# Will this change to a Trainium2 kernel pass its check?

The kernel runs 3 model parts in a row (pythia, phi, minicpm) on the 8 cores of one Trainium2 chip. It is written with Tile and Bass and kept as a source tree under src/, which a build step joins into one file. The check builds it, runs it in the instruction-level simulator with the race detector on, and compares the outputs with a reference. The source before the change passes.

## The change

~~~diff
--- a/src/main.py
+++ b/src/main.py
@@ -16,10 +16,11 @@
     "phi.up pythia.last_stores pythia.end",
     "phi.qkv minicpm.hand minicpm.fetch pythia.stored",
     "minicpm.cache phi.down",
-    "phi.second minicpm.prepare",
+    "minicpm.more_cache phi.first minicpm.prepare",
+    "minicpm.last_cache phi.second",
     "minicpm.early phi.values",
-    "phi.third minicpm.turn phi.third minicpm.ask phi.third minicpm.ask phi.third",
-    "minicpm.keys phi.third minicpm.keys phi.third minicpm.keys minicpm.keys",
+    "phi.third minicpm.turn phi.third minicpm.ask phi.third minicpm.ask phi.third minicpm.ask phi.third",
+    "minicpm.keys phi.third minicpm.keys phi.third minicpm.keys phi.third",
     "phi.reopen minicpm.score",
     "minicpm.more phi.settled",
     "minicpm.context",
--- a/src/minicpm/config.py
+++ b/src/minicpm/config.py
@@ -21,8 +21,8 @@
 SCALE = 0.102062073
 WINDOW = 32
 Q = Chunks((0, 14), (14, 20))
-GATE_UP = Chunks((0, 3), (3, 7), (7, 10), (10, 13), (13, 17), (17, 20))
-GATE_UP_IN = ("keys", "score", "score", "more", "context", "context")
+GATE_UP = Chunks((0, 2), (2, 5), (5, 8), (8, 12), (12, 15), (15, 18), (18, 20))
+GATE_UP_IN = ("early", "keys", "keys", "score", "more", "context", "context")
 DOWN = Chunks((0, 2), (2, 4), (4, 5))
 ROW_GC = 0
 ROW_COS = ROW_GC + C
--- a/src/minicpm/front.py
+++ b/src/minicpm/front.py
@@ -5,7 +5,7 @@
 from src.minicpm.cache import early_latents, new_latent, new_latent_rows, rot_evacuations, rot_transposes
 from src.minicpm.config import B, BL, C, EPS, HE, HL, HQ, KV, Q, QW, ROT, ROW
 from src.minicpm.constants import fills, late_constants, new_latent_constants, rope_constants
-from src.minicpm.loads import gate_up, w_o, w_uv
+from src.minicpm.loads import gate_up
 def transpose_x(k):
     for half in range(2):
         out = k.whole16("x", half)[:, 0 : 10 * B].rearrange("p (t b) -> p t b", b=B)
@@ -71,7 +71,6 @@
     new_latent_constants(k)
     late_constants(k)
 def turn_x(k):
-    k.stream.run("minicpm_w_uv", [w_uv(k)])
     transpose_x(k)
     sum_of_squares(k)
 def rms_of_x(k):
@@ -81,6 +80,7 @@
     project_queries(k)
     rms_of_x(k)
     project_new_latent(k)
+    yield
     turn_queries(k)
     rms_to_columns(k)
     finish_new_latent(k)
@@ -90,10 +90,9 @@
     absorb_w_uk(k)
     send_queries(k)
 def keys(k):
-    k.stream.run("minicpm_w_o", [w_o(k), *gate_up(k, "keys")])
+    k.stream.run("minicpm_gate_up", gate_up(k, "keys"))
     rot_transposes(k, 0)
     rot_evacuations(k, 0, "va")
-    yield
     early_latents(k, 0)
     new_latent_rows(k)
     yield
--- a/src/minicpm/layer.py
+++ b/src/minicpm/layer.py
@@ -4,7 +4,7 @@
 from src.minicpm.attention import context_stage, more, score
 from src.minicpm.ffn import ffn
 from src.minicpm.front import ask, keys, prepare, turn_x
-from src.minicpm.loads import cache as cache_loads, query_weights, rope_keys_of_all, vectors, w_q
+from src.minicpm.loads import cache as cache_loads, gate_up, query_weights, rope_keys_of_all, vectors, w_o, w_q, w_uv
 from src.minicpm.mix import mix, x2
 def hand(k):
     k.stream.run("minicpm_queries", query_weights(k))
@@ -12,15 +12,20 @@
     k.stream.run("minicpm_vectors", [*vectors(k), *w_q(k, 1)])
 def cache(k):
     k.stream.run("minicpm_cache", cache_loads(k, 0, 1))
+def more_cache(k):
+    k.stream.run("minicpm_more_cache", [*rope_keys_of_all(k), *cache_loads(k, 2)])
+def last_cache(k):
+    k.stream.run("minicpm_last_cache", [*cache_loads(k, 3), w_uv(k)])
 def early(k):
-    k.stream.run("minicpm_early", [*rope_keys_of_all(k), *cache_loads(k, 2, 3)], k.xch.triggers[-1])
+    k.stream.run("minicpm_early", [w_o(k), *gate_up(k, "early")])
 class MiniCPM(Layer):
     NAME = "minicpm"
     TILES, BANKS, SHARDS, WARM = plan.TILES, plan.BANKS, config.SHARDS, config.WARM
     ASK_FLOWS, FLOWS, LAST_FLOWS = config.ASK_FLOWS, config.FLOWS, config.LAST_FLOWS
     STAGES = {
-        "hand": hand, "fetch": fetch, "cache": cache, "prepare": prepare, "early": early, "turn": turn_x, "ask": ask,
-        "keys": keys, "score": score, "more": more, "context": context_stage, "mix": mix, "x2": x2, "ffn": ffn,
+        "hand": hand, "fetch": fetch, "cache": cache, "more_cache": more_cache, "prepare": prepare,
+        "last_cache": last_cache, "early": early, "turn": turn_x, "ask": ask, "keys": keys, "score": score,
+        "more": more, "context": context_stage, "mix": mix, "x2": x2, "ffn": ffn,
     }
     def start(self):
         self.banks = [self.bank("whole", [P, BANK], at=n) for n in range(8)]
--- a/src/minicpm/plan.py
+++ b/src/minicpm/plan.py
@@ -8,10 +8,12 @@
     **Q.tiles("wq", lambda n: [P, n, QW], lambda load: "fetch ask" if load else "hand ask"),
     "wkv": held([P, KD, KV], "hand ask"),
     "wuk": held([P, 2, HL * HE], "hand prepare"),
-    **{f"lat{i}": held([P, ST, C], ("cache", "cache", "early", "early")[i] + " context") for i in range(BL)},
-    **{f"rot{n}": held([P, 32, ROT], "early keys") for n in range(2)},
-    "wuv": held([P, 2, H, HE], "turn mix"),
-    "wo": held([P, 4, 5, NL], "keys x2"),
+    **{
+        f"lat{i}": held([P, ST, C], ("cache", "cache", "more_cache", "last_cache")[i] + " context") for i in range(BL)
+    },
+    **{f"rot{n}": held([P, 32, ROT], "more_cache keys") for n in range(2)},
+    "wuv": held([P, 2, H, HE], "last_cache mix"),
+    "wo": held([P, 4, 5, NL], "early x2"),
     **GATE_UP.tiles("wg", lambda n: [P, 2, n, FL], lambda load: f"{GATE_UP_IN[load]} ffn"),
     **DOWN.tiles("wd", lambda n: [P, n, D], "mix ffn"),
     **{f"wdl{n}": held([P, D // 2], "mix ffn") for n in range(2)},
--- a/src/phi/config.py
+++ b/src/phi/config.py
@@ -16,6 +16,7 @@
 CHUNKS = D // CW
 PAIRED = ((0, 1), (2, 3), (4,))
 CUT = 2 * CW
+FIRST = JT - 2
 REST = NL - 2 * P
 MIXED = 3
 HALF = (slice(0, REST), slice(REST, P))
--- a/src/phi/down.py
+++ b/src/phi/down.py
@@ -5,7 +5,7 @@
 from src.phi.attention import (
     exponentiate, mix_values, row_max, scores, transpose_mix, transpose_p, transpose_qk,
 )
-from src.phi.config import AHEAD, CHUNKS, CUT, CW, HALF, JT, NL, PAIRED, TT
+from src.phi.config import AHEAD, CHUNKS, CUT, CW, FIRST, HALF, JT, NL, PAIRED, TT
 from src.phi.qkv import finish_qk, finish_v, project_qk, project_v
 from src.phi.up import finish_up
 def columns(first, later, j, c):
@@ -84,10 +84,16 @@
         for c in chunks:
             take_out(k, 0, c, "va"[c % 2])
     send_ahead(k)
+def first(k):
+    open_down(k, 1, PAIRED[0])
+    first_columns(k, 0, FIRST)
+def first_columns(k, j0, j1):
+    for c in PAIRED[0]:
+        hidden(k, 1, c, j0, j1)
 def second(k):
-    project_qk(k, 1, *range(4))
+    project_qk(k, 1, 0, 1)
     hand_ahead(k)
-    project_qk(k, 1, 4)
+    project_qk(k, 1, 2, 3, 4)
 def values(k):
     finish_qk(k, 1)
     project_v(k, 1, 0, 20)
@@ -96,31 +102,27 @@
     k.xch.close()
 def third(k):
     k.xch.open([k.recv[0][:], *k.heir.asked()], 1 + k.heir.ASK_FLOWS)
-    first = PAIRED[0]
-    each = lambda j0, j1: [hidden(k, 1, c, j0, j1) for c in first]
-    yield
-    open_down(k, 1, first)
-    each(0, 1)
     yield
     transpose_qk(k, 1)
+    yield
+    first_columns(k, FIRST, JT - 1)
+    yield
+    first_columns(k, JT - 1, JT)
     k.act.preload_act_table_set("exp_and_others")
     yield
     send_partial(k, 0)
-    each(1, 3)
     scores(k, 1)
     for pair in range(2):
         row_max(k, 1, pair)
         exponentiate(k, 1, pair)
-    each(3, 7)
     yield
     transpose_p(k, 1, 0, "v")
     transpose_p(k, 1, 1, "a")
     yield
     mix_values(k, 1)
-    each(7, 9)
+    yield
     transpose_mix(k, 1, "a")
-    each(9, JT)
-    close_chunks(k, first)
+    close_chunks(k, PAIRED[0])
 def close_chunks(k, chunks):
     mixed(k, 1, chunks)
     for c in chunks:
--- a/src/phi/layer.py
+++ b/src/phi/layer.py
@@ -1,7 +1,7 @@
 from src.common.layer import Layer
 from src.phi import config, plan
 from src.phi.config import EARLY
-from src.phi.down import down, last, leave, second, third, values
+from src.phi.down import down, first, last, leave, second, third, values
 from src.phi.loads import early_weights, first_weights, vectors
 from src.phi.out import end, final, reopen, rows_leave, stores
 from src.phi.qkv import qkv
@@ -23,7 +23,7 @@
     STAGES = {
         "fetch": fetch, "hand": hand, "begin": begin, "lift": lift, "up": up,
         "qkv": qkv, "down": down,
-        "second": second, "values": values, "third": third, "last": last, "leave": leave,
+        "first": first, "second": second, "values": values, "third": third, "last": last, "leave": leave,
         "out0": rows_leave(0), "out1": rows_leave(1),
         "reopen": reopen, "settled": end, "final": final, "stores": stores,
         "end": end,
--- a/src/phi/plan.py
+++ b/src/phi/plan.py
@@ -1,7 +1,7 @@
 from src.common.arena import held
 from src.common.base import CORES, D, F32, KD, P
 from src.phi.config import (
-    AHEAD, CUT, DC, DOWN_EARLY, EARLY, E, FL, HL, JT, KC, KS, MIXED, NL, QKV, ROT, ROWS, T, TT, UP, UP_EARLY,
+    AHEAD, CUT, DC, DOWN_EARLY, EARLY, E, FIRST, FL, HL, JT, KC, KS, MIXED, NL, QKV, ROT, ROWS, T, TT, UP, UP_EARLY,
 )
 def came(n):
     return next((f"early{e}" for e, (a, b) in enumerate(EARLY) if a <= n - UP_EARLY < b), "fetch")
@@ -9,7 +9,10 @@
     **UP.tiles("wup", lambda n: [P, n, FL], lambda load: f"{came(load)} up"),
     **QKV.tiles("wqk", lambda n: [P, 2, n, NL], lambda load: f"{came(len(UP) + load)} second"),
     **QKV.tiles("wv", lambda n: [P, n, NL], "begin values"),
-    **{f"wda{j}": held([P, CUT], ("begin" if j < DOWN_EARLY else "up") + " third") for j in range(JT)},
+    **{
+        f"wda{j}": held([P, CUT], ("begin" if j < DOWN_EARLY else "up") + (" first" if j < FIRST else " third"))
+        for j in range(JT)
+    },
     **{f"wdb{j}": held([P, D - CUT], ("begin" if j < DOWN_EARLY else "up") + " last") for j in range(JT)},
     **{f"woa{j}": held([P, CUT], "qkv third") for j in range(MIXED)},
     **{f"wob{j}": held([P, D - CUT], "qkv last") for j in range(MIXED)},
@@ -38,9 +41,9 @@
     "scaled": held([P, KC, T], "up", F32),
     **{f"saved{n}": held([P, JT // 2, TT, P + 2], ("up qkv", "up down")[n], F32) for n in range(2)},
     **{f"hid{tt}": held([P, JT, P], ("qkv down", "qkv last")[tt]) for tt in range(TT)},
-    "full": held([P, 2, NL], "qkv values", F32),
-    "turn_a": held([P, 2 * HL, 2 * ROT], "qkv values", F32),
-    "turn_b": held([P, 2 * HL, 2 * ROT], "qkv values", F32),
+    **{f"full{tt}": held([P, 2, NL], ("qkv", "values")[tt], F32) for tt in range(TT)},
+    **{f"turn_a{tt}": held([P, 2 * HL, 2 * ROT], ("qkv", "values")[tt], F32) for tt in range(TT)},
+    **{f"turn_b{tt}": held([P, 2 * HL, 2 * ROT], ("qkv", "values")[tt], F32) for tt in range(TT)},
     "qk": held([P, TT, 2 * HL, E], "qkv third"),
     "qkT": held([E, 2 * HL, T], "down third"),
     "v": held([P, TT, NL], "qkv third"),
@@ -78,6 +81,6 @@
     "mix": (3, 7),
     "turned_mix": (6, 7),
     "down": ((0, 1, 2, 4, 5), (4, 5, 3, 4, 5)),
-    "ahead": 2,
+    "ahead": 3,
 }
 
--- a/src/phi/qkv.py
+++ b/src/phi/qkv.py
@@ -21,10 +21,10 @@
 def finish_v(k, tt):
     k.add("v", k.v[:, tt, :], k.v_acc[tt][:], k.bqkv[:, 2, :])
 def finish_qk(k, tt):
-    full, turned = k.new("full"), 2 * ROT
+    full, turned = k.full[tt], 2 * ROT
     k.add("v", full[:], k.qk_acc[tt][:, :, :NL], k.bqkv[:, 0:2, :])
     heads = full[:].rearrange("p i (h e) -> p (i h) e", h=HL)
-    scratch = k.new("turn_a")[:], k.new("turn_b")[:]
+    scratch = k.turn_a[tt][:], k.turn_b[tt][:]
     turn_heads(k, "v", k.qk[:, tt, :, 0:turned], heads[:, :, 0:turned], k.cos2[:, tt], k.sin2[:, tt], scratch)
     k.copy("a", k.qk[:, tt, :, turned:], heads[:, :, turned:])
 def qkv(k):
~~~

## Review

The diff changes "ahead" from bank 2 to bank 3 in src/phi/plan.py and renames several tiles there. Which PSUM banks does each phi stage use, and which other phi tiles name bank 3 or bank 2 in that same table?

~~~text
$ cat -n src/phi/plan.py | sed -n '1,80p'
1	from src.common.arena import held
2	from src.common.base import CORES, D, F32, KD, P
3	from src.phi.config import (
4	    AHEAD, CUT, DC, DOWN_EARLY, EARLY, E, FL, HL, JT, KC, KS, MIXED, NL, QKV, ROT, ROWS, T, TT, UP, UP_EARLY,
5	)
6	def came(n):
7	    return next((f"early{e}" for e, (a, b) in enumerate(EARLY) if a <= n - UP_EARLY < b), "fetch")
8	TILES = {
9	    **UP.tiles("wup", lambda n: [P, n, FL], lambda load: f"{came(load)} up"),
10	    **QKV.tiles("wqk", lambda n: [P, 2, n, NL], lambda load: f"{came(len(UP) + load)} second"),
11	    **QKV.tiles("wv", lambda n: [P, n, NL], "begin values"),
12	    **{f"wda{j}": held([P, CUT], ("begin" if j < DOWN_EARLY else "up") + " third") for j in range(JT)},
13	    **{f"wdb{j}": held([P, D - CUT], ("begin" if j < DOWN_EARLY else "up") + " last") for j in range(JT)},
14	    **{f"woa{j}": held([P, CUT], "qkv third") for j in range(MIXED)},
15	    **{f"wob{j}": held([P, D - CUT], "qkv last") for j in range(MIXED)},
16	    "gain_bias": held([2 * KS, DC], "hand begin"),
17	    "rows": held([1, len(ROWS), NL], "hand up"),
18	    "gbf": held([P, KD, 2], "begin up", F32),
19	    "bout": held([P, 2, NL], "begin up"),
20	    "bsum": held([P, NL], "begin down", F32),
21	    "bqkv": held([P, 3, NL], "begin values"),
22	    "bup": held([P, JT], "hand up"),
23	    "bupf": held([P, JT], "begin down", F32),
24	    "up_bias": held([P, JT], "qkv down", F32),
25	    "cos": held([P, TT, ROT], "hand up"),
26	    "sin": held([P, TT, ROT], "hand up"),
27	    "cos2": held([P, TT, 2, ROT], "up values", F32),
28	    "sin2": held([P, TT, 2, ROT], "up values", F32),
29	    **{f"x{tt}": held([P, D], "hand lift") for tt in range(TT)},
30	    "xg": held([P, KD, TT, P + 2], "begin up"),
31	    "hT": held([P, KD, T], "up values"),
32	    "stats": held([P, TT, KS, 6], "begin lift", F32),
33	    "mv": held([P, TT, 2], "lift", F32),
34	    "factors": held([P, 2, TT], "lift", F32),
35	    **{f"parts{n}": held([P, 2, TT], "lift up") for n in range(2)},
36	    "spread": held([P, 2, T], "up down", F32),
37	    "shifts": held([P, KC, T], "up", F32, bufs=2),
38	    "scaled": held([P, KC, T], "up", F32),
39	    **{f"saved{n}": held([P, JT // 2, TT, P + 2], ("up qkv", "up down")[n], F32) for n in range(2)},
40	    **{f"hid{tt}": held([P, JT, P], ("qkv down", "qkv last")[tt]) for tt in range(TT)},
41	    "full": held([P, 2, NL], "qkv values", F32),
42	    "turn_a": held([P, 2 * HL, 2 * ROT], "qkv values", F32),
43	    "turn_b": held([P, 2 * HL, 2 * ROT], "qkv values", F32),
44	    "qk": held([P, TT, 2 * HL, E], "qkv third"),
45	    "qkT": held([E, 2 * HL, T], "down third"),
46	    "v": held([P, TT, NL], "qkv third"),
47	    "neg": held([P, TT, HL], "down third", F32),
48	    "sums": held([P, TT, HL], "down third", F32),
49	    "inverse": held([P, TT, HL], "down third", F32),
50	    "p0": held([P, HL, P], "down"),
51	    "p1": held([P, HL, T], "third"),
52	    "pT0": held([P, HL, 1, P], "down"),
53	    "pT1": held([P, HL, 2, P], "third"),
54	    "mix": held([P, TT, MIXED * P], "down third"),
55	    **{f"mixT{tt}": held([P, MIXED, P], ("down", "third last")[tt]) for tt in range(TT)},
56	    **{f"partial{tt}": held([P, D], ("down settled", "third end")[tt]) for tt in range(TT)},
57	    **{f"recv{tt}": held([P, CORES, NL], ("third out0", "final out1")[tt]) for tt in range(TT)},
58	    "recv_ahead": held([P, 2, NL], "qkv second"),
59	    "ahead": held([P, 3 * AHEAD], "down second"),
60	    "mine": held([2 * AHEAD, 1, NL], "second values"),
61	    "xres": held([P, TT, NL], "begin down"),
62	    "total": held([P, TT, NL], "down out1", F32),
63	    **{f"four{tt}": held([P, 4, NL], f"out{tt}") for tt in range(TT)},
64	    **{f"two{tt}": held([P, 2, NL], f"out{tt}", F32) for tt in range(TT)},
65	    **{f"sum{tt}": held([P, NL], ("out0 end", "final end")[tt]) for tt in range(TT)},
66	}
67	BANKS = {
68	    "wait": 0,
69	    "gains": 5,
70	    "turned": ((6, 7), (6,), (7,), (6,), (7,)),
71	    "spread": 7,
72	    "up": (0, 1, 2, 3, 4, 5),
73	    "qk": (6, 6),
74	    "v": (3, 3),
75	    "heads": (6, 3),
76	    "scores": ((7, 3), (6, 7)),
77	    "probs": ((6, 7), (6, 7)),
78	    "mix": (3, 7),
79	    "turned_mix": (6, 7),
80	    "down": ((0, 1, 2, 4, 5), (4, 5, 3, 4, 5)),
~~~

The table answers: v uses bank 3, heads and mix also use 3, chunks 0 and 1 of row 1 of down use 4 and 5, and chunks 3 and 4 of row 0 use 4 and 5 too. How do open_down, hidden and hand_ahead of src/phi/down.py, named in the diff, take those banks?

~~~text
$ cat -n src/phi/down.py | sed -n '1,80p'
1	from src.common.base import CORES, P
2	from src.common.constants import selection
3	from src.common.exchange import all_to_all, hand_on
4	from src.common.reduce import add_residual, tree_sum
5	from src.phi.attention import (
6	    exponentiate, mix_values, row_max, scores, transpose_mix, transpose_p, transpose_qk,
7	)
8	from src.phi.config import AHEAD, CHUNKS, CUT, CW, HALF, JT, NL, PAIRED, TT
9	from src.phi.qkv import finish_qk, finish_v, project_qk, project_v
10	from src.phi.up import finish_up
11	def columns(first, later, j, c):
12	    at = c * CW
13	    return first[j][:, at : at + CW] if at < CUT else later[j][:, at - CUT : at - CUT + CW]
14	def open_down(k, tt, chunks, banks=None):
15	    for c in chunks:
16	        k.down_acc[tt, c] = banks[k.bank_number("down", [tt, c])] if banks else k.bank("down", [P, CW], at=[tt, c])
17	def hidden(k, tt, c, j0, j1):
18	    for j in range(j0, j1):
19	        k.mm(k.down_acc[tt, c][:], k.hid[tt][:, j, :], columns(k.wda, k.wdb, j, c), start=j == 0, stop=False)
20	def mixed(k, tt, chunks):
21	    of = lambda j, c: columns(k.woa, k.wob, j, c)
22	    for c in chunks:
23	        for j in range(2):
24	            k.mm(k.down_acc[tt, c][:], k.mixT[tt][:, j, :], of(j, c), stop=False)
25	    for c, half in zip(chunks, HALF):
26	        k.mm(k.down_acc[tt, c][:], k.mixT[tt][half, 2, :], of(2, c)[half])
27	def take_out(k, tt, c, letter):
28	    k.copy(letter, k.partial[tt][:, c * CW : (c + 1) * CW], k.down_acc[tt, c][:])
29	def by_core(tile):
30	    return tile[:].rearrange("p (s n) -> p s n", s=CORES)
31	def prepare_residual(k):
32	    for tt in range(TT):
33	        add_residual(k, k.total[:, tt, :], k.xres[:, tt, :], k.bsum[:])
34	    k.pool.memset(k.ahead[:], 0.0)
35	    selection(k, k.ahead[:, AHEAD : 2 * AHEAD], k.ident[:].rearrange("p (b a) -> p a b", a=AHEAD))
36	def send_ahead(k):
37	    rows = k.heir.x.shape[0]
38	    all_to_all(k, k.recv_ahead[:], by_core(k.partial[0])[0:rows], "R (h a) S n -> S (R a) h n", a=AHEAD)
39	def hand_ahead(k):
40	    rows = k.heir.x.shape[0]
41	    acc = k.bank("ahead", [rows, NL])
42	    for h in range(2):
43	        select = k.ahead[:, AHEAD * (1 - h) : AHEAD * (1 - h) + rows]
44	        k.xch.reader(k.mm(acc[:], select, k.recv_ahead[:, h, :], start=h == 0, stop=h == 1))
45	    k.add("v", k.mine[:, 0, :], acc[:], k.total[0:rows, 0, :])
46	    hand_on(k, k.xch.flow(), k.heir.x[:], k.mine[:])
47	    k.copy("p", k.heir.xs[:], k.mine[:, 0, :])
48	def send_partial(k, tt):
49	    all_to_all(k, k.recv[tt][:], by_core(k.partial[tt]), "R p S n -> S p R n")
50	def reduce_partial(k, tt):
51	    tree_sum(k, k.sum[tt][:], k.recv[tt][:], k.four[tt][:], k.two[tt][:], k.total[:, tt, :])
52	def down(k):
53	    prepare_residual(k)
54	    open_down(k, 0, range(CHUNKS))
55	    each = lambda j, *chunks: [hidden(k, 0, c, j, j + 1) for c in chunks or range(CHUNKS)]
56	    each(0, 0, 1, 2)
57	    transpose_qk(k, 0)
58	    each(0, 3, 4)
59	    each(1, 0, 1)
60	    scores(k, 0)
61	    for pair in range(2):
62	        row_max(k, 0, pair)
63	        exponentiate(k, 0, pair)
64	    k.act.preload_act_table_set("gelu_apprx_tanh_and_others")
65	    finish_up(k, 5, 7)
66	    each(1, 2, 3, 4)
67	    each(2)
68	    each(3)
69	    transpose_p(k, 0, 0, "v")
70	    transpose_p(k, 0, 1, "v")
71	    each(4, 0, 1, 2)
72	    mix_values(k, 0)
73	    finish_up(k, 7, JT)
74	    each(4, 3, 4)
75	    each(5, 0, 1, 2)
76	    transpose_mix(k, 0, "v")
77	    each(5, 3, 4)
78	    each(6)
79	    each(7)
80	    for chunks in PAIRED:
~~~

Row 1 of down reopens banks 4 and 5 after take_out of row 0, and hand_ahead adds from bank 3 into mine. Candidate hazards: bank sharing with minicpm, moved tile lifetimes, the lost trigger argument in early, flow counts. From the hunk in src/minicpm/plan.py: which tile lifetimes does minicpm hold beside those?

~~~text
$ cat -n src/minicpm/plan.py | sed -n '1,80p'
1	from src.common.arena import held
2	from src.common.base import CORES, D, F32, KD, P
3	from src.minicpm.config import (
4	    B, BL, C, DOWN, FL, GATE_UP, GATE_UP_IN, H, HE, HL, HQ, KT_F, KV, NB, NL, Q, QW, REM, ROT, ROW, ROW_END, ST,
5	    WINDOW,
6	)
7	TILES = {
8	    **Q.tiles("wq", lambda n: [P, n, QW], lambda load: "fetch ask" if load else "hand ask"),
9	    "wkv": held([P, KD, KV], "hand ask"),
10	    "wuk": held([P, 2, HL * HE], "hand prepare"),
11	    **{f"lat{i}": held([P, ST, C], ("cache", "cache", "early", "early")[i] + " context") for i in range(BL)},
12	    **{f"rot{n}": held([P, 32, ROT], "early keys") for n in range(2)},
13	    "wuv": held([P, 2, H, HE], "turn mix"),
14	    "wo": held([P, 4, 5, NL], "keys x2"),
15	    **GATE_UP.tiles("wg", lambda n: [P, 2, n, FL], lambda load: f"{GATE_UP_IN[load]} ffn"),
16	    **DOWN.tiles("wd", lambda n: [P, n, D], "mix ffn"),
17	    **{f"wdl{n}": held([P, D // 2], "mix ffn") for n in range(2)},
18	    "wdr": held([REM, D], "mix ffn"),
19	    "rows": held([1, ROW_END], "fetch prepare"),
20	    "gat": held([P, KD], "fetch turn"),
21	    "gmt": held([P, KD], "fetch ffn"),
22	    "s4": held([P, B], "prepare ffn"),
23	    "ranks": held([B, CORES], "prepare keys", F32),
24	    "sel4": held([B, BL], "prepare"),
25	    "sel": held([B, BL, 64], "prepare keys"),
26	    "idp": held([P, 2, H], "prepare context"),
27	    "gcb": held([P, C], "prepare score"),
28	    "cm": held([B, KV], "prepare keys", F32),
29	    "sm": held([B, ROT], "prepare keys", F32),
30	    "rope": held([P, ROT], "prepare ask"),
31	    "cs": held([P, 2], "prepare", F32),
32	    "nsin": held([P, 1], "prepare", F32),
33	    "m7": held([B, 2], "prepare", F32),
34	    "x": held([B, D], "hand turn"),
35	    "xs": held([B, NL], "hand x2"),
36	    "xt": held([P, KD, B], "turn ask"),
37	    "sqjunk": held([B, D], "turn"),
38	    "ssum": held([B, 1], "turn ask", F32),
39	    "ra": held([B, 1], "ask", F32),
40	    "rab": held([B, HQ], "ask", F32),
41	    "rat": held([HQ, B], "ask", F32),
42	    "wukt": held([HE, HL, 2, P], "prepare ask"),
43	    "qpart": held([P, QW + WINDOW], "prepare ask"),
44	    "kvpart": held([P, KV], "ask"),
45	    "qt": held([HQ, HL * B], "ask"),
46	    "qsend": held([B, HL * ROW], "ask more"),
47	    "kvsend": held([B, KV], "ask more"),
48	    "qrecv": held([B, HL * ROW], "turn score"),
49	    "kvrecv": held([B, KV], "turn keys"),
50	    "nrow": held([B, KV], "keys", F32),
51	    "nturn": held([B, ROT], "keys", F32),
52	    "dexp": held([B, CORES, KV], "keys"),
53	    "junk": held([P, C], "keys"),
54	    "ssq": held([P, 2], "keys", F32),
55	    "rst": held([P, 2], "keys score", F32),
56	    "nlat": held([P, 2, C + ROT], "keys context"),
57	    "ncol": held([P, 2, 6], "score"),
58	    "snew": held([P, 2], "score context", F32),
59	    "qe": held([P, 2, BL, 64], "prepare more"),
60	    "qr": held([P, BL, 64], "prepare more"),
61	    **{f"kt{i}": held([P, ST, P, 2], ("keys score", "keys score", "score more", "more")[i]) for i in range(BL)},
62	    "rott": held([P, BL * 4, P], "keys more"),
63	    "pm": held([P, 8, P, 2], "more context"),
64	    **{f"ptw{i}": held([P, 2, 8, H, 2], "context") for i in range(2)},
65	    **{f"mx{i}": held([P, 4], "score context", F32) for i in range(2)},
66	    **{f"m4{i}": held([P, 1], "score context", F32) for i in range(2)},
67	    **{f"nb{i}": held([P, 1], "score context", F32) for i in range(2)},
68	    **{f"sums{i}": held([P, 5], "score context", F32) for i in range(2)},
69	    **{f"total{i}": held([P, 1], "context", F32) for i in range(2)},
70	    **{f"rs{i}": held([P, 1], "context", F32) for i in range(2)},
71	    **{f"rsb{i}": held([P, 2, H], "context", F32) for i in range(2)},
72	    **{f"dg{i}": held([P, 2, H], "context") for i in range(2)},
73	    "ctxt": held([P, 2, BL, H], "context mix"),
74	    "mixrow": held([P, 640], "mix ffn"),
75	    "mrecv": held([P, 640], "score x2"),
76	    "mixt": held([P, 5, 4, B], "x2"),
77	    "part": held([P, NL], "x2 ffn"),
78	    "x2s": held([B, KD, B], "x2 ffn"),
79	    "x2t": held([P, KD, B], "score ffn"),
80	    "h2t": held([P, KD, B], "ffn"),
~~~

The lines stopped before the bank table; the rot tiles run early to keys, wuk hand to prepare, wukt prepare to ask. What does the rest of this file assign: which bank numbers do minicpm stages take while phi row 1 sits in 3, 4 and 5?

~~~text
$ cat -n src/minicpm/plan.py | sed -n '81,140p'
81	    "sq2": held([P, KD, B], "ffn"),
82	    "sqs": held([P, B], "ffn"),
83	    "r2": held([P, 1], "ffn", F32),
84	    "gz": held([P, 224], "mix ffn", F32),
85	    "hid": held([P, 224], "ffn"),
86	    "hidt": held([P, KT_F, B], "ffn"),
87	    "hidr": held([REM, B], "ffn"),
88	    "psend": held([P, CORES, NB], "ffn"),
89	    "precv": held([P, CORES, NB], "ffn"),
90	    "fin": held([P, NB], "ffn"),
91	    "orow": held([B, D], "ffn"),
92	}
93	BANKS = {
94	    "whole": (0, 1, 2, 3, 4, 5, 6, 7),
95	    "wait": {"mix": 2, "x2": 0, "activation": 2, "hid": 2, "shares": 0},
96	    "x": (0, 1),
97	    "rows": 0,
98	    "rms": 2,
99	    "w_uk": (1, 2),
100	    "new": 1,
101	    "queries": 2,
102	    "turned": 0,
103	    "absorbed": (0, 1),
104	    "rope": 3,
105	    "keys": (0, 5),
106	    "staging": (((2, 3), (0, 1)), ((2, 3), (0, 1)), ((4, 5), (6, 7)), ((4, 5), (6, 7))),
107	    "position": (6, 7),
108	    "columns": 7,
109	    "received": (4, 0, 1),
110	    "scores": ((0, 1, 2, 3), (4, 5, 6, 7)),
111	    "weights": {(0, 0): (0, 1), (0, 2): (2, 3), (1, 0): (1, 3), (1, 2): (4, 5), (1, 3): (1, 3)},
112	    "context": (0, 2),
113	    "reciprocals": (2, 6),
114	    "heads": (0, 1, 2),
115	    "mix": (7, 0, 1, 3, 4),
116	    "w_o": (2, 6),
117	    "x2": (3, 4),
118	    "gate_up": 5,
119	    "squares": 7,
120	    "hid": (0, 1, 3, 4),
121	    "down": (2, 7, 0),
122	    "out": 6,
123	}
~~~

The bank table shows keys on (0, 5), the last two staging entries on (4, 5) and (6, 7), and received on (4, 0, 1); each touches 4 or 5, the banks of the first two chunks of phi row 1 of down. After the change one phi.third follows each keys, so where does the keys generator in src/minicpm/front.py place its parts?

~~~text
$ cat -n src/minicpm/front.py | sed -n '46,106p'
46	    heads = lambda ap: ap.rearrange("p (h b) -> p h b", b=B)
47	    q = k.whole("turned")[0:HQ, 0 : HL * B]
48	    k.mul("v", heads(k.qt[:]), heads(q), k.rat[:].unsqueeze(1).to_broadcast([HQ, HL, B]))
49	def absorb_w_uk(k):
50	    dst = k.qsend[:, 0 : HL * ROW].rearrange("b (h c) -> b h c", c=ROW)
51	    where = [(0, 0), (0, 1), (0, 2), (1, 0), (1, 1)]
52	    outs = [k.whole("absorbed", bank)[GROUPS[g], 0:C] for bank, g in where]
53	    rope = k.whole("rope")[0:B, 0 : HL * ROT].rearrange("b (h r) -> b h r", r=ROT)
54	    for h in range(HL):
55	        k.mm(outs[h], k.qt[0:HE, B * h : B * h + B], k.wukt[:, h].rearrange("e n c -> e (n c)"), start=True)
56	    for h in range(HL):
57	        k.mm(rope[:, h, :], k.qt[64:96, B * h : B * h + B], k.rope[64:96, :], start=h == 0)
58	    for h, (bank, _) in enumerate(where):
59	        k.copy("va"[bank], dst[:, h, 0:C], outs[h])
60	    k.copy("a", dst[:, :, C:ROW], rope)
61	def _to_sequences(k, there, here):
62	    all_to_all(k, there[:], here[:], "R (S i) f -> S (R i) f", i=BL)
63	def send_new_latent(k):
64	    _to_sequences(k, k.kvrecv, k.kvsend)
65	def send_queries(k):
66	    _to_sequences(k, k.qrecv, k.qsend)
67	def prepare(k):
68	    fills(k)
69	    rope_constants(k)
70	    transpose_w_uk(k)
71	    new_latent_constants(k)
72	    late_constants(k)
73	def turn_x(k):
74	    k.stream.run("minicpm_w_uv", [w_uv(k)])
75	    transpose_x(k)
76	    sum_of_squares(k)
77	def rms_of_x(k):
78	    inverse_rms(k, k.ra[:], k.ssum[:], D, EPS)
79	    k.copy("v", k.rab[:], k.ra[:].to_broadcast([B, HQ]))
80	def ask(k):
81	    project_queries(k)
82	    rms_of_x(k)
83	    project_new_latent(k)
84	    turn_queries(k)
85	    rms_to_columns(k)
86	    finish_new_latent(k)
87	    send_new_latent(k)
88	    queries_to_sbuf(k)
89	    yield
90	    absorb_w_uk(k)
91	    send_queries(k)
92	def keys(k):
93	    k.stream.run("minicpm_w_o", [w_o(k), *gate_up(k, "keys")])
94	    rot_transposes(k, 0)
95	    rot_evacuations(k, 0, "va")
96	    yield
97	    early_latents(k, 0)
98	    new_latent_rows(k)
99	    yield
100	    early_latents(k, 1)
101	    yield
102	    new_latent(k)
103	    rot_transposes(k, 1)
~~~

After the change early_latents(k, 1) stands in the second keys part, new_latent and rot_transposes(k, 1) in the third, each before the phi.third part holding close_chunks, so a likely hazard is bank 5. Following rot_transposes, early_latents and new_latent into src/minicpm/cache.py, imported by front.py: which banks does each take?

~~~text
$ cat -n src/minicpm/cache.py | sed -n '1,76p'
1	from src.common import pipeline
2	from src.common.base import ACT, ALU, CORES, F32, P
3	from src.common.norm import inverse_rms
4	from src.common.pe import turn
5	from src.common.softmax import exponentials
6	from src.minicpm.config import B, C, EPS, H, KV, ROT, SCALE
7	def rot_transposes(k, pair):
8	    slots = lambda n: k.rot[pair][:, 4 * n : 4 * n + 4, :].rearrange("p t r -> p (t r)")
9	    turn(k, [(k.whole16("keys", pair)[:, P * n : P * n + P], slots(n)) for n in range(8)])
10	def rot_evacuations(k, pair, engines):
11	    src = k.whole16("keys", pair).rearrange("p (u n i s) -> p u i n s", u=2, n=4, i=2)
12	    dst = k.rott[:, 8 * pair : 8 * pair + 8, :].rearrange("p (i n) (s u) -> p u i n s", i=2, u=2)
13	    for u in range(2):
14	        k.copy(engines[u], dst[:, u], src[:, u])
15	def _half(half):
16	    return [4 * n + 2 * half + j for n in range(4) for j in range(2)]
17	def lat_transposes(k, i, half):
18	    for n, t in enumerate(_half(half)):
19	        words = k.lat[i][:, t, :].bitcast(F32)
20	        for g in range(2):
21	            rows, out = slice(64 * g, 64 * g + 64), k.whole("staging", [i, half, g])
22	            last = k.tr(out[:, 64 * n : 64 * n + 64], words[rows, :], k.identf[rows, rows])
23	    return last
24	def lat_evacuation(k, i, half, g, letter):
25	    words = k.kt[i][:].rearrange("w t p k -> w t (p k)").bitcast(F32)
26	    dst = words.rearrange("w (n h j) p -> w h n j p", h=2, j=2)[:, half]
27	    src = k.whole("staging", [i, half, g]).rearrange("w (n j s) -> w n j s", j=2, s=64)
28	    return k.copy(letter, dst[:, :, :, 64 * g : 64 * g + 64], src)
29	def latents(k, i, half, engines):
30	    lat_transposes(k, i, half)
31	    for g, letter in enumerate(engines):
32	        lat_evacuation(k, i, half, g, letter)
33	def early_latents(k, i):
34	    def step(half):
35	        drain = lambda g, letter: (k.engine(letter), lambda: lat_evacuation(k, i, half, g, letter))
36	        banks = [k.banks[k.bank_number("staging", [i, half, g])] for g in range(2)]
37	        return lambda: lat_transposes(k, i, half), [drain(g, letter) for g, letter in enumerate("va")], banks
38	    steps = [step(half) for half in range(2)]
39	    pipeline.run(k, f"early_latents{i}", steps, len(steps), whole=[k.kt[i], k.lat[i], k.identf])
40	def new_latent_rows(k):
41	    raw, rope, spread = k.kvrecv, KV - ROT, [B, CORES, KV]
42	    k.mul("p", k.nrow[:], raw[:], k.cm[:])
43	    k.mul("p", k.nturn[:, 0:16], raw[:, rope + 16 : KV], k.sm[:, 0:16])
44	    k.mul("p", k.nturn[:, 16:32], raw[:, rope : rope + 16], k.sm[:, 16:32])
45	    k.add("p", k.nrow[:, rope:], k.nrow[:, rope:], k.nturn[:])
46	    ranks = k.ranks[:].unsqueeze(2).to_broadcast(spread)
47	    k.mul("p", k.dexp[:], k.nrow[:].unsqueeze(1).to_broadcast(spread), ranks)
48	def new_latent(k):
49	    rows = [k.whole("position", pair)[:, 0 : C + ROT] for pair in range(2)]
50	    for pair in range(2):
51	        sel = k.sel[:, 2 * pair : 2 * pair + 2, :].rearrange("q s m -> q (s m)")
52	        k.mm(rows[pair], sel, k.dexp[:].rearrange("q r j -> q (r j)"), start=True)
53	    for pair in range(2):
54	        k.act.activation(k.junk[:], rows[pair][:, 0:C], ACT.Square, accum_out=k.ssq[:, pair : pair + 1])
55	    inverse_rms(k, k.rst[:], k.ssq[:], C, EPS)
56	    for pair in range(2):
57	        k.copy("a", k.nlat[:, pair, C:], rows[pair][:, C:])
58	def new_latent_values(k):
59	    for pair in range(2):
60	        row, rms = k.whole("position", pair)[:, 0:C], k.rst[:, pair : pair + 1]
61	        k.dve.scalar_tensor_tensor(k.nlat[:, pair, 0:C], row, rms, k.gcb[:], ALU.mult, ALU.mult)
62	def new_latent_columns(k):
63	    columns = k.whole("columns")[:, 384:396]
64	    for pair in range(2):
65	        for n, cols in enumerate((slice(0, C, 2), slice(1, C, 2), slice(C + ROT - P, C + ROT))):
66	            out = columns[:, 6 * pair + 2 * n : 6 * pair + 2 * n + 2]
67	            k.mm(out, k.nlat[:, pair, cols], k.ident[:, 0:P:64], start=pair == 0 and n == 0)
68	    k.copy("v", k.ncol[:].rearrange("p a b -> p (a b)"), columns)
69	def new_scores(k):
70	    out = k.whole("columns")
71	    for s in range(2):
72	        rows = slice(64 * s, 64 * s + 64)
73	        for pair in range(2):
74	            for n in range(2):
75	                col = k.ncol[:, pair, 2 * n + s : 2 * n + s + 1]
76	                k.mm(out[rows, pair : pair + 1], k.qe[:, n, 2 * pair + s, :], col, start=pair == 0 and n == 0)
~~~

The lines put rot_transposes(k, 1) in whole16("keys", 1), which is bank 5, and new_latent in position, banks 6 and 7; early_latents takes k.banks entries 0 to 3. Where in src do bank, whole, whole16 and held turn a number into a tile?

~~~text
$ grep -rnE 'def (bank|whole|whole16|held|bank_number|start|new|open|close|release|flow|reader|asked|early_triggers)\b|\.banks\b|tile_pool|\.release|triggers' src
src/pythia/layer.py:21:    def start(self):
src/common/layer.py:20:    def start(self):
src/common/arena.py:21:def held(shape, life, dtype=BF16, bufs=1):
src/common/arena.py:61:    def bank_number(self, owner, purpose, at):
src/common/arena.py:66:    def bank(self, owner, purpose, at, shape, dtype):
src/common/arena.py:95:    def new(self, name):
src/common/arena.py:98:    def bank(self, purpose, shape, dtype=F32, at=None):
src/common/arena.py:100:    def bank_number(self, purpose, at=None):
src/common/exchange.py:14:    def open(self, shared, flows, counted=True, own_barrier=False):
src/common/exchange.py:21:        self.triggers, self.sources, self.told, self.settled = [], [], 0, 0
src/common/exchange.py:22:    def close(self):
src/common/exchange.py:32:    def flow(self):
src/common/exchange.py:38:        self.triggers.append(self.cc.last_trigger)
src/common/exchange.py:46:    def reader(self, inst):
src/common/exchange.py:47:        return free_of(self.tc, inst, self.triggers, "the arrivals cover the data")
src/common/exchange.py:96:        self.settled, self.sources, self.told = len(self.triggers), [], 0
src/common/exchange.py:98:        broadcasts = len(self.triggers) - self.settled
src/phi/down.py:135:        whole_chunks(k, chunks, k.heir.banks)
src/phi/layer.py:18:            k.stream.run(f"phi_early{n}_{i}", [one], k.xch.triggers[-1] if k.xch.triggers else None)
src/phi/layer.py:32:    def start(self):
src/minicpm/mix.py:57:    k.stream.run("minicpm_late", late(k), k.xch.triggers[-1])
src/minicpm/layer.py:16:    k.stream.run("minicpm_early", [*rope_keys_of_all(k), *cache_loads(k, 2, 3)], k.xch.triggers[-1])
src/minicpm/layer.py:25:    def start(self):
src/minicpm/layer.py:26:        self.banks = [self.bank("whole", [P, BANK], at=n) for n in range(8)]
src/minicpm/layer.py:27:        self.banks16 = [b[:].bitcast(BF16) for b in self.banks]
src/minicpm/layer.py:28:    def asked(self):
src/minicpm/layer.py:34:    def whole(self, purpose, at=None):
src/minicpm/layer.py:35:        return self.banks[self.bank_number(purpose, at)][:]
src/minicpm/layer.py:36:    def whole16(self, purpose, at=None):
src/minicpm/cache.py:36:        banks = [k.banks[k.bank_number("staging", [i, half, g])] for g in range(2)]
~~~

The grep points to src/common/arena.py line 66 for bank and to src/minicpm/layer.py line 26, where start takes eight whole banks once; when that start runs the grep did not show. What does arena.py do for a bank still held by another owner, and where does it place tiles whose lifetimes changed?

~~~text
$ cat -n src/common/arena.py | sed -n '1,80p'
1	from itertools import count, takewhile
2	from typing import NamedTuple
3	from src.common.base import BF16, F32, P
4	from src.common.packing import pack
5	SBUF_BYTES = 207 * 1024
6	BANK_BYTES = 2048
7	ALIGN = 32
8	WIDTH = {BF16: 2, F32: 4}
9	class Held(NamedTuple):
10	    shape: tuple
11	    first: str
12	    last: str
13	    dtype: object
14	    bufs: int
15	    @property
16	    def bytes(self):
17	        n = WIDTH[self.dtype]
18	        for width in self.shape[1:]:
19	            n *= width
20	        return -(-n // ALIGN) * ALIGN * self.bufs
21	def held(shape, life, dtype=BF16, bufs=1):
22	    stages = life.split()
23	    return Held(tuple(shape), stages[0], stages[-1], dtype, bufs)
24	def lives(plans, timeline):
25	    begin, steps = {}, {}
26	    for n, stages in enumerate(timeline):
27	        for stage in stages.split():
28	            begin.setdefault(stage, n)
29	            steps[stage] = n
30	    staged = {stage.split(".")[0] for stage in steps}
31	    out = {}
32	    for owner, (tiles, _) in plans.items():
33	        for name, tile in tiles.items():
34	            ends = (0, len(timeline))
35	            if owner in staged:
36	                ends = begin[f"{owner}.{tile.first}"], steps[f"{owner}.{tile.last}"]
37	            assert ends[0] <= ends[1], f"{owner}.{name} ends before it begins"
38	            out[owner, name] = (tile.bytes, *ends)
39	    return out
40	class Arena:
41	    def __init__(self, ctx, tc, plans, timeline):
42	        self.plans, self.timeline, self.step, self.keys = plans, timeline, 0, {}
43	        self.lives = lives(plans, timeline)
44	        self.at = pack(self.lives, SBUF_BYTES)
45	        self.sbuf = ctx.enter_context(tc.sbuf_pool(name="arena", bufs=1))
46	        self.psum = ctx.enter_context(tc.psum_pool(name="banks", bufs=1))
47	    def check(self, owner, name):
48	        _, first, last = self.lives[owner, name]
49	        assert first <= self.step <= last, f"{owner}.{name} is used in '{self.timeline[self.step]}', outside its life"
50	    def check_view(self, view):
51	        self.check(*self.keys[view.tensor.name])
52	    def tile(self, owner, name):
53	        held, label = self.plans[owner][0][name], f"{owner}_{name}"
54	        at = self.at[owner, name]
55	        tile = self.sbuf.tile(list(held.shape), held.dtype, name=label, tag=label, bufs=held.bufs, offset=at)
56	        self.keys[tile[:].tensor.name] = owner, name
57	        return tile
58	    def finish(self):
59	        unused = set(self.lives) - set(self.keys.values())
60	        assert not unused, f"tiles that nothing names: {sorted(unused)}"
61	    def bank_number(self, owner, purpose, at):
62	        n = self.plans[owner][1][purpose]
63	        for key in at if isinstance(at, list) else [] if at is None else [at]:
64	            n = n[key]
65	        return n
66	    def bank(self, owner, purpose, at, shape, dtype):
67	        n = self.bank_number(owner, purpose, at)
68	        return self.psum.tile(shape, dtype, name=f"{owner}_{purpose}_b{n}", offset=n * BANK_BYTES)
69	class Series:
70	    def __init__(self, scope, name, n):
71	        self.scope, self.name, self.n = scope, name, n
72	    def __len__(self):
73	        return self.n
74	    def __getitem__(self, i):
75	        if not 0 <= i < self.n:
76	            raise IndexError(f"{self.name}{i}")
77	        return getattr(self.scope, f"{self.name}{i}")
78	class Scope:
79	    def __init__(self, arena, owner, outer=None):
80	        self._arena, self._owner, self._outer, self._placed = arena, owner, outer, {}
~~~

Line 68 makes a psum.tile at its bank's fixed offset on each call of bank, and nothing there refuses one that overlaps another; SBUF places are packed from lives and check asserts them. In lib/concourse, what do tiles with overlapping offsets do: wait for the release of the older tile, or order by access?

~~~text
$ grep -rnE 'overlap.*(tile|pool|release|offset)|(tile|pool|release|offset).*overlap|reuse.*offset|fixed offset|stale|deadlock' lib/concourse
(library or docs, not printed)
~~~

The hits showed that the scheduler file tile_scheduler.py, lines 95 to 222, reports deadlocks; how overlapping fixed offsets are ordered was not shown. So: do the pages in docs state whether a tile given an explicit offset over an older one waits for its release, or orders by access?

~~~text
$ grep -rnE 'offset=|overlap(s|ping)? .*tile|tiles? .*overlap|released? (when|after|at|by)|last (use|access|reader)' docs
(library or docs, not printed)
~~~

The grep points to docs/trainium-docs/programming-models/02-tile.md, lines 48 to 71: tiles placed with offset= may overlap, and the first write to one waits for the last use of tiles written before it on those bytes. What exactly does the section say of writing a tile, then using an older one again on those bytes: a wait, a refusal, or a faulty read?

~~~text
$ cat -n docs/trainium-docs/programming-models/02-tile.md | sed -n '44,74p'
(library or docs, not printed)
~~~

The page says, of tiles placed with offset=, that the first write to one waits for the last use of the tiles written before it on the same bytes. The bank table puts keys 1 and phi's down chunk 1 of row 1 both on 5, and close_chunks comes later. Does src fix the engines to program order, and where does it step the generators?

~~~text
$ grep -rnE 'manual_schedule|TileContext|priority|reorder|in_order|schedule|next\(|\.start\(\)|"whole"|TIMELINE|k\.whole(16)?\("(staging|received|gate_up|keys)"' src
src/main.py:6:TIMELINE = (
src/main.py:34:    run(tc, LAYERS, TIMELINE, ins, outs)
src/pythia/attention.py:36:    ready = next((f for f in k.flight if f.stage == "scored" and now - f.at >= 2), None)
src/pythia/attention.py:37:    done = next((f for f in k.flight if f.stage == "transposed"), None)
src/common/report.py:5:from src.main import LAYERS, TIMELINE
src/common/report.py:8:    tiles = lives(plans, TIMELINE)
src/common/report.py:10:    for n, stages in enumerate(TIMELINE):
src/common/layer.py:19:        self.start()
src/common/stream.py:44:        return next((n, t - a) for n, (a, b) in enumerate(self.cuts) if a <= t < b)
src/common/program.py:15:        ctx.enter_context(tc.manual_schedule())
src/common/program.py:25:                    pieces[stage] = next(pieces[stage], None) or pieces[stage]
src/common/program.py:27:            assert not isgenerator(rest) or next(rest, "done") == "done", f"pieces of {stage} that the timeline lacks"
src/phi/plan.py:7:    return next((f"early{e}" for e, (a, b) in enumerate(EARLY) if a <= n - UP_EARLY < b), "fetch")
src/phi/up.py:32:        at = next(at for b, at in UP_AT[tt][first : first + 1])
src/minicpm/layer.py:26:        self.banks = [self.bank("whole", [P, BANK], at=n) for n in range(8)]
src/minicpm/plan.py:94:    "whole": (0, 1, 2, 3, 4, 5, 6, 7),
src/minicpm/attention.py:10:    regions = [k.whole16("received", n)[:, 0 : HL * B] for n in range(3)]
src/minicpm/ffn.py:9:    return k.whole("gate_up")[rows, 0:448].rearrange("p (j n) -> p j n", j=2)
src/minicpm/cache.py:9:    turn(k, [(k.whole16("keys", pair)[:, P * n : P * n + P], slots(n)) for n in range(8)])
src/minicpm/cache.py:11:    src = k.whole16("keys", pair).rearrange("p (u n i s) -> p u i n s", u=2, n=4, i=2)
src/minicpm/cache.py:21:            rows, out = slice(64 * g, 64 * g + 64), k.whole("staging", [i, half, g])
src/minicpm/cache.py:27:    src = k.whole("staging", [i, half, g]).rearrange("w (n j s) -> w n j s", j=2, s=64)
~~~

The grep answered both: src/common/program.py line 15 enters tc.manual_schedule(), and line 25 steps generators with next. In that order the third keys part takes bank 5 before the last phi.third part. The question for this run: does the build report a cycle of waits there, and on which tile?

## Verdict

1. The change opens the first two chunks of phi row 1 of down in phi.first, closes them in the eighth phi.third part, and cuts keys from four parts to three, each followed by a phi.third part.
2. Banks: src/phi/plan.py line 80 gives chunks (0, 1) of row 1 banks 4 and 5. src/minicpm/plan.py line 105 gives keys (0, 5), so rot_transposes(k, 1), cache.py lines 8-9, writes bank 5.
3. Before: rot_transposes(k, 1) stood in the fourth keys part (front.py lines 101-103), after the sixth and last phi.third part, which held close_chunks.
4. Now it stands in the third keys part; the timeline puts the eighth phi.third part, transpose_mix and close_chunks, after it.
5. 02-tile.md line 48, on tiles placed with offset=: the first write to one waits for the last use of the tiles written before it on the same bytes. The whole tile's bank 5 likely sees its first write here, so it waits for the closing matmuls and their copy.
6. program.py line 15 uses manual_schedule, so those matmuls likely stand behind the transposes on one engine: a cycle. This weighs most.
7. new_latent's banks 6 and 7 also meet phi's turned_mix bank 7, line 79; unresolved, same direction.
8. Not closed: ahead in bank 3 against v, the trigger dropped from early, the SBUF packing, and asked flows. They weigh less than step 6.
Outcome: deadlock.

Forecast: deadlock.

## The check

~~~text
tile_stack_pythia_phi_minicpm.py: 47 modules, 2893 lines
E   concourse.bass_interp.DeadlockException: Deadlock detected!
E   Tile minicpm_wg3_8769 (needed by I-10558, InstRemoteWaitInc from src/common/stream.py:22) is waiting for a slot of tag 'minicpm_wg3' (without tag= or offset=, a tile's tag is its name) of pool 'arena' (bufs=1); live tiles on the bytes of that tag's free slots: phi_woa0_7948, phi_woa1_7950.
E   Tile minicpm_whole_b5_105 (needed by I-8741, InstMatmult from src/common/layer.py:25) is waiting for a slot of tag 'offset=10240 bytes=2048 bufs=1 align_bytes=32' of pool 'banks' (bufs=1); all of that tag's slots are held by phi_down_b5_8269.
E   If the tiles on a line above must be live at the same time, raise bufs= for their tag or give some of them another tag.
E   If tiles on the same bytes must be live at the same time, give one of them other bytes, for example with offset= or a larger ring window.
Core 0 deadlocked waiting for tile slot minicpm_wg3_8769 (space=SB, bytes=1638400, tag=Some("minicpm_wg3_arena_95")) in I-10558
Core 0 deadlocked waiting for tile slot minicpm_whole_b5_105 (space=PSUM, bytes=262144, tag=Some("offset=10240 bytes=2048 bufs=1 align_bytes=32_banks_98")) in I-8741
(cores stuck: [0]; every core's waits and its program are in check.log)
1 failed
~~~

## Finding the cause

The build reported two slot waits: minicpm_whole_b5 for I-8741, held by phi_down_b5, and minicpm_wg3 for I-10558, on bytes of phi_woa0 and phi_woa1. From the timeline hunk in src/main.py: in which order do the keys and phi.third parts stand now, and what follows them?

~~~text
$ cat -n src/main.py | sed -n '1,36p'
1	from src.common.program import run, shards_of
2	from src.minicpm.layer import MiniCPM
3	from src.phi.layer import Phi
4	from src.pythia.layer import Pythia
5	LAYERS = (Pythia, Phi, MiniCPM)
6	TIMELINE = (
7	    "pythia.head",
8	    "pythia.two",
9	    "pythia.up",
10	    "pythia.rest phi.fetch",
11	    "phi.hand pythia.down0 phi.early0 pythia.down0 phi.early0 pythia.down0 pythia.down0",
12	    "pythia.down1 phi.early1 pythia.down1 phi.early1 pythia.down1 phi.early1 pythia.down1",
13	    "pythia.down2 phi.early2 pythia.down2 pythia.down2 pythia.down2",
14	    "pythia.down3 phi.early3 pythia.down3 pythia.down3 phi.early3" + " pythia.down3" * 5,
15	    "phi.begin pythia.stores phi.lift pythia.last",
16	    "phi.up pythia.last_stores pythia.end",
17	    "phi.qkv minicpm.hand minicpm.fetch pythia.stored",
18	    "minicpm.cache phi.down",
19	    "minicpm.more_cache phi.first minicpm.prepare",
20	    "minicpm.last_cache phi.second",
21	    "minicpm.early phi.values",
22	    "phi.third minicpm.turn phi.third minicpm.ask phi.third minicpm.ask phi.third minicpm.ask phi.third",
23	    "minicpm.keys phi.third minicpm.keys phi.third minicpm.keys phi.third",
24	    "phi.reopen minicpm.score",
25	    "minicpm.more phi.settled",
26	    "minicpm.context",
27	    "minicpm.mix phi.out0 phi.last",
28	    "minicpm.x2",
29	    "minicpm.ffn phi.final phi.leave phi.out0 minicpm.ffn phi.stores phi.out1 phi.out1 minicpm.ffn phi.stores"
30	    " minicpm.ffn phi.end",
31	)
32	def input_shard_spec():
33	    return shards_of(LAYERS)
34	def tile_stack_pythia_phi_minicpm_kernel(tc, ins, outs):
35	    run(tc, LAYERS, TIMELINE, ins, outs)
~~~

The timeline read from the same file settles the parts of the row; the generators still need counting. Following src/common/program.py line 25, printed by the grep: does each name in a row run one part, and does the builder refuse a generator with parts left over or a part too many?

~~~text
$ cat -n src/common/program.py | sed -n '1,32p'
1	from contextlib import ExitStack
2	from inspect import isgenerator
3	from itertools import pairwise
4	from src.common import constants
5	from src.common.arena import Arena
6	from src.common.layer import Core
7	class Program:
8	    def __init__(self, ctx, tc, layers, timeline, ins, outs):
9	        plans = {"shared": (constants.TILES, {})} | {layer.NAME: (layer.TILES, layer.BANKS) for layer in layers}
10	        self.timeline, self.arena = timeline, Arena(ctx, tc, plans, timeline)
11	        core = Core(tc, self.arena)
12	        self.layers = [layer(core, inputs_of(layer.NAME, ins), out) for layer, out in zip(layers, outs)]
13	        for one, next_one in pairwise(self.layers):
14	            one.heir = next_one
15	        ctx.enter_context(tc.manual_schedule())
16	    def run(self):
17	        by_name, pieces = {k.NAME: k for k in self.layers}, {}
18	        for step, stages in enumerate(self.timeline):
19	            self.arena.step = step
20	            for stage in stages.split():
21	                if stage not in pieces:
22	                    owner, name = stage.split(".")
23	                    pieces[stage] = by_name[owner].STAGES[name](by_name[owner])
24	                if isgenerator(pieces[stage]):
25	                    pieces[stage] = next(pieces[stage], None) or pieces[stage]
26	        for stage, rest in pieces.items():
27	            assert not isgenerator(rest) or next(rest, "done") == "done", f"pieces of {stage} that the timeline lacks"
28	        self.arena.finish()
29	def inputs_of(layer, ins):
30	    return {name.removeprefix(f"{layer}_"): v for name, v in ins.items() if name.startswith(f"{layer}_")}
31	def shards_of(layers):
32	    return {f"{layer.NAME}_{name}": axes for layer in layers for name, axes in layer.SHARDS.items()}
~~~

The row in src/main.py has keys, phi.third three times over; by these lines each name steps one part; line 27 calls next once more, so it runs one part left over and refuses a generator with two or more left. Now from src/phi: which calls take phi banks through k.bank?

~~~text
$ grep -rnE 'k\.bank\(|^def |banks=|heir\.banks' src/phi
src/phi/down.py:11:def columns(first, later, j, c):
src/phi/down.py:14:def open_down(k, tt, chunks, banks=None):
src/phi/down.py:16:        k.down_acc[tt, c] = banks[k.bank_number("down", [tt, c])] if banks else k.bank("down", [P, CW], at=[tt, c])
src/phi/down.py:17:def hidden(k, tt, c, j0, j1):
src/phi/down.py:20:def mixed(k, tt, chunks):
src/phi/down.py:27:def take_out(k, tt, c, letter):
src/phi/down.py:29:def by_core(tile):
src/phi/down.py:31:def prepare_residual(k):
src/phi/down.py:36:def send_ahead(k):
src/phi/down.py:39:def hand_ahead(k):
src/phi/down.py:41:    acc = k.bank("ahead", [rows, NL])
src/phi/down.py:48:def send_partial(k, tt):
src/phi/down.py:50:def reduce_partial(k, tt):
src/phi/down.py:52:def down(k):
src/phi/down.py:87:def first(k):
src/phi/down.py:90:def first_columns(k, j0, j1):
src/phi/down.py:93:def second(k):
src/phi/down.py:97:def values(k):
src/phi/down.py:103:def third(k):
src/phi/down.py:126:def close_chunks(k, chunks):
src/phi/down.py:130:def whole_chunks(k, chunks, banks=None):
src/phi/down.py:135:def last(k):
src/phi/down.py:137:        whole_chunks(k, chunks, k.heir.banks)
src/phi/down.py:138:def leave(k):
src/phi/norm.py:5:def chunk(k, tt, c):
src/phi/norm.py:7:def spread_gain_bias(k):
src/phi/norm.py:8:    acc = k.bank("gains", [P, KC, 2, KS])
src/phi/norm.py:13:def turn_x(k, c):
src/phi/norm.py:16:    tiles = [k.bank("turned", [P, n, TT, P], dtype, [c, h]) for h in range(KC // n)]
src/phi/norm.py:25:def scale_x(k, c):
src/phi/norm.py:29:def norm_stats(k, c):
src/phi/norm.py:32:def finish_stats(k):
src/phi/norm.py:40:def spread_stats(k):
src/phi/norm.py:41:    acc = k.bank("spread", [P, 2, T])
src/phi/norm.py:51:def normalize(k, t0, t1):
src/phi/layer.py:9:def fetch(k):
src/phi/layer.py:11:def hand(k):
src/phi/layer.py:13:def early(n):
src/phi/plan.py:6:def came(n):
src/phi/up.py:15:def open_up(k):
(84 lines in all)
~~~

The grep printed 40 of its 84 lines; the third generator itself has so far been seen only in the diff. Read in the changed src/phi/down.py: where do the parts of third lie between its yields, and which part runs transpose_mix and close_chunks?

~~~text
$ cat -n src/phi/down.py | sed -n '80,145p'
80	    for chunks in PAIRED:
81	        for c in chunks:
82	            hidden(k, 0, c, 8, JT)
83	        mixed(k, 0, chunks)
84	        for c in chunks:
85	            take_out(k, 0, c, "va"[c % 2])
86	    send_ahead(k)
87	def first(k):
88	    open_down(k, 1, PAIRED[0])
89	    first_columns(k, 0, FIRST)
90	def first_columns(k, j0, j1):
91	    for c in PAIRED[0]:
92	        hidden(k, 1, c, j0, j1)
93	def second(k):
94	    project_qk(k, 1, 0, 1)
95	    hand_ahead(k)
96	    project_qk(k, 1, 2, 3, 4)
97	def values(k):
98	    finish_qk(k, 1)
99	    project_v(k, 1, 0, 20)
100	    finish_v(k, 1)
101	    k.xch.settle()
102	    k.xch.close()
103	def third(k):
104	    k.xch.open([k.recv[0][:], *k.heir.asked()], 1 + k.heir.ASK_FLOWS)
105	    yield
106	    transpose_qk(k, 1)
107	    yield
108	    first_columns(k, FIRST, JT - 1)
109	    yield
110	    first_columns(k, JT - 1, JT)
111	    k.act.preload_act_table_set("exp_and_others")
112	    yield
113	    send_partial(k, 0)
114	    scores(k, 1)
115	    for pair in range(2):
116	        row_max(k, 1, pair)
117	        exponentiate(k, 1, pair)
118	    yield
119	    transpose_p(k, 1, 0, "v")
120	    transpose_p(k, 1, 1, "a")
121	    yield
122	    mix_values(k, 1)
123	    yield
124	    transpose_mix(k, 1, "a")
125	    close_chunks(k, PAIRED[0])
126	def close_chunks(k, chunks):
127	    mixed(k, 1, chunks)
128	    for c in chunks:
129	        take_out(k, 1, c, "va"[c % 2])
130	def whole_chunks(k, chunks, banks=None):
131	    open_down(k, 1, chunks, banks)
132	    for c in chunks:
133	        hidden(k, 1, c, 0, JT)
134	    close_chunks(k, chunks)
135	def last(k):
136	    for chunks in PAIRED[1:]:
137	        whole_chunks(k, chunks, k.heir.banks)
138	def leave(k):
139	    send_partial(k, 1)
~~~

The lines show that transpose_mix and close_chunks stand in the last part of third, behind the third keys part; the grep for the bank calls was cut short at 40 lines. This patch is to answer: does putting new_latent and rot_transposes(k, 1) behind that part clear both slot waits, with the tiles otherwise as the change has them?

The message names whole_b5, needed by a matmul, and phi_down_b5, which holds bank 5. Under the manual order of src/common/program.py line 15, src/phi/down.py line 88 opens banks 4 and 5 and line 125 closes them in the eighth part of third. The change removed one yield from keys in src/minicpm/front.py, and src/main.py line 23 now ends with phi.third. So the third part of keys, which runs new_latent and rot_transposes(k, 1), is placed before close_chunks. The transposes write bank 5 and wait for the copy in take_out, whose matmuls stand behind them. woa0 and woa1 are read by the same late matmuls, so wg3 likely waits for that reason. new_latent's bank 7 likely meets turned_mix there too.

~~~diff
--- a/src/main.py
+++ b/src/main.py
@@ -20,7 +20,7 @@
     "minicpm.last_cache phi.second",
     "minicpm.early phi.values",
     "phi.third minicpm.turn phi.third minicpm.ask phi.third minicpm.ask phi.third minicpm.ask phi.third",
-    "minicpm.keys phi.third minicpm.keys phi.third minicpm.keys phi.third",
+    "minicpm.keys phi.third minicpm.keys phi.third minicpm.keys phi.third minicpm.keys",
     "phi.reopen minicpm.score",
     "minicpm.more phi.settled",
     "minicpm.context",
--- a/src/minicpm/front.py
+++ b/src/minicpm/front.py
@@ -93,6 +93,7 @@
     k.stream.run("minicpm_gate_up", gate_up(k, "keys"))
     rot_transposes(k, 0)
     rot_evacuations(k, 0, "va")
+    yield
     early_latents(k, 0)
     new_latent_rows(k)
     yield
~~~

The keys generator has four parts again and the last one follows close_chunks, so bank 5 is free before rot_transposes(k, 1) and bank 7 before new_latent. The build likely completes without a cycle and the kernel likely passes; the SBUF packing and the flow counts stay as the change set them.

~~~text
tile_stack_pythia_phi_minicpm.py: 47 modules, 2894 lines
Relative error of output 0 in the simulator: 3.905e-03
Relative error of output 1 in the simulator: 5.795e-03
Relative error of output 2 in the simulator: 7.261e-03
1 passed
~~~

The fix was run again with one part left out at a time (lines of the changed kernel):
- src/main.py:23: needed; without it: E   AssertionError: minicpm.sel is used in 'minicpm.ffn phi.final phi.leave phi.out0 minicpm.ffn phi.stores phi.out1 phi.out1 minicpm.ffn phi.stores minicpm.ffn phi.end', outside its life
- src/minicpm/front.py:96: needed; without it: E   concourse.bass_interp.DeadlockException: Deadlock detected!

## Why

The change opens phi_down_b5 in phi.first; its closing matmuls and copy stand in close_chunks, in the last phi.third part. The new timeline and the yield dropped from keys put new_latent and rot_transposes(k, 1) ahead of those matmuls under manual_schedule, program.py line 15. For tiles placed with offset=, 02-tile.md has the first write wait for the last use of those written earlier on the same bytes. The build stopped with minicpm_whole_b5 waiting for bank 5, held by phi_down_b5. With the yield and a fourth minicpm.keys after the last phi.third the check passed; without the yield the build deadlocked again. The runs do not isolate bank 5 from bank 7 or the wg3 wait. In these runs the build deadlocked where the timeline stepped rot_transposes(k, 1) before close_chunks, and the check passed where it stepped it after.

Read before the verdict: src/phi/plan.py:1-80, src/phi/down.py:1-80, src/minicpm/plan.py:1-80, src/minicpm/plan.py:81-140, src/minicpm/front.py:46-106, src/minicpm/cache.py:1-76, src/common/arena.py:1-80, docs/trainium-docs/programming-models/02-tile.md:44-74.
